# Will this change to a Trainium2 kernel pass its check?

The kernel runs 4 model parts in a row (moonenc, mixerb, ret350, qwenmoe) on the 8 cores of one Trainium2 chip. It is written with Tile and Bass and kept as a source tree under src/, which a build step joins into one file. The check builds it, runs it in the instruction-level simulator with the race detector on, and compares the outputs with a reference. The source before the change passes.

## The change

~~~diff
--- a/src/qwenmoe/attention.py
+++ b/src/qwenmoe/attention.py
@@ -1,44 +1,72 @@
 from src.common import vectors
 from src.common.base import ACT, ALU, AX, BF16, F32
 from src.qwenmoe.config import HEADS, TOKENS
-BLOCKS = ((0, 0), (1, 0), (1, 1))
-def scores(k, h):
-    nc, qT, kT = k.nc, k.buf("qw.qT"), k.buf("qw.kT")
-    rows = slice(64 * h, 64 * (h + 1))
-    ps = k.bank(3 + h, (128, 2, TOKENS), F32)
-    for j in range(2):
-        n, own = 128 * (j + 1), slice(128 * j, 128 * (j + 1))
+TURNS = ((0, 0), (1, 0), (1, 1))
+TILES = [(h, j) for h in range(HEADS) for j in range(2)]
+NAMES = ("scored", "topped", "lit", "scaled", "turned", "copied0", "copied1", "mixed", "out")
+class Attention:
+    def __init__(self, k):
+        self.k, self.nc = k, k.nc
+        self.qT, self.kT, self.v, self.top, self.sum, self.p, self.pT, self.mixT = (k.buf("qw." + n) for n in ("qT", "kT", "v", "max", "sum", "p", "pT", "mixT"))
+        self.ident, self.mask = k.buf("ident"), k.buf("qw.mask")
+        self.scores = [k.bank(b, (128, TOKENS), F32) for b in (2, 3, 4, 7)]
+        self.flat, self.out = ([k.bank(b + h, s, d) for h in range(HEADS)] for b, s, d in ((5, (128, 3, 128), BF16), (0, (128, TOKENS), F32)))
+        self.sem = {n: k.signal("qwen_" + n) for n in NAMES}
+    def done(self):
+        lists = {
+            ("scored", 4): [self.qT, self.kT, self.mask],
+            ("topped", 4): self.scores,
+            ("lit", 4): [*self.scores, self.top],
+            ("scaled", 4): [self.p, self.sum],
+            ("turned", 2): [self.p, self.ident],
+            ("copied0", 1): [self.flat[0], self.pT],
+            ("copied1", 1): [self.flat[1], self.pT],
+            ("mixed", 2): [self.v, self.pT],
+            ("out", 2): [*self.out, self.mixT, self.k.buf("columns")],
+        }
+        return {(self.sem[n], count): [t[:] for t in tiles] for (n, count), tiles in lists.items()}
+    def score(self, i, h, j):
+        nc, ps, n, own = self.nc, self.scores[i], 128 * (j + 1), slice(128 * j, 128 * (j + 1))
+        rows = slice(64 * h, 64 * (h + 1))
         for s in range(2):
-            nc.tensor.matmul(ps[:, j, 0:n], lhsT=qT[rows, s, own], rhs=kT[rows, s, 0:n], start=s == 0, stop=False, skip_group_check=True)
-        nc.tensor.matmul(ps[:, j, own], lhsT=k.buf("ident")[:], rhs=k.buf("qw.mask")[:], start=False, stop=True, skip_group_check=True)
-        nc.vector.tensor_reduce(k.buf("qw.max")[:, h, j : j + 1], ps[:, j, 0:n], axis=AX.X, op=ALU.max, negate=True)
-    return ps
-def weights(k, h, ps):
-    nc, p, total = k.nc, k.buf("qw.p"), k.buf("qw.sum")
-    for j in range(2):
-        n = 128 * (j + 1)
-        nc.scalar.activation(p[:, h, j, 0:n], ps[:, j, 0:n], ACT.Exp, bias=k.buf("qw.max")[:, h, j : j + 1], accum_out=total[:, h, j : j + 1])
-    nc.vector.reciprocal(total[:, h, :], total[:, h, :])
-    for j in range(2):
-        n = 128 * (j + 1)
-        nc.vector.tensor_scalar(p[:, h, j, 0:n], p[:, h, j, 0:n], total[:, h, j : j + 1], None, op0=ALU.mult)
-def mixed(k, h):
-    nc, p, pT, v = k.nc, k.buf("qw.p"), k.buf("qw.pT"), k.buf("qw.v")
-    ps = k.bank(5 + h, (128, 3, 128), BF16)
-    for b, (j, i) in enumerate(BLOCKS):
-        nc.tensor.transpose(ps[:, b, :], p[:, h, j, 128 * i : 128 * (i + 1)], k.buf("ident")[:])
-    nc.vector.tensor_copy(pT[:, h], ps[:])
-    out = k.bank(h, (128, TOKENS), F32)
-    cols = slice(128 * h, 128 * (h + 1))
-    nc.tensor.matmul(out[:], lhsT=v[:, 0, cols], rhs=pT[:, h, 0:2].rearrange("p b t -> p (b t)"), start=True, stop=False, skip_group_check=True)
-    nc.tensor.matmul(out[:, 128:], lhsT=v[:, 1, cols], rhs=pT[:, h, 2], start=False, stop=True, skip_group_check=True)
-    nc.scalar.activation(k.buf("qw.mixT")[:, h], out[:], ACT.Identity, bias=vectors.columns(k, "qwenmoe_b_v")[:, h : h + 1])
+            nc.tensor.matmul(ps[:, 0:n], lhsT=self.qT[rows, s, own], rhs=self.kT[rows, s, 0:n], start=s == 0, stop=False, skip_group_check=True)
+        nc.tensor.matmul(ps[:, own], lhsT=self.ident[:], rhs=self.mask[:], start=False, stop=True, skip_group_check=True).then_inc(self.sem["scored"], 1)
+        nc.vector.wait_ge(self.sem["scored"], i + 1)
+        nc.vector.tensor_reduce(self.top[:, h, j : j + 1], ps[:, 0:n], axis=AX.X, op=ALU.max, negate=True).then_inc(self.sem["topped"], 1)
+        nc.scalar.wait_ge(self.sem["topped"], i + 1)
+        nc.scalar.activation(self.p[:, h, j, 0:n], ps[:, 0:n], ACT.Exp, bias=self.top[:, h, j : j + 1], accum_out=self.sum[:, h, j : j + 1]).then_inc(self.sem["lit"], 1)
+    def scale(self, h):
+        nc = self.nc
+        nc.vector.wait_ge(self.sem["lit"], 2 * (h + 1))
+        nc.vector.reciprocal(self.sum[:, h, :], self.sum[:, h, :])
+        for j in range(2):
+            p = self.p[:, h, j, 0 : 128 * (j + 1)]
+            nc.vector.tensor_scalar(p, p, self.sum[:, h, j : j + 1], None, op0=ALU.mult).then_inc(self.sem["scaled"], 1)
+    def turn(self, h):
+        nc = self.nc
+        nc.tensor.wait_ge(self.sem["scaled"], 2 * (h + 1))
+        for b, (j, i) in enumerate(TURNS):
+            last = nc.tensor.transpose(self.flat[h][:, b, :], self.p[:, h, j, 128 * i : 128 * (i + 1)], self.ident[:])
+        last.then_inc(self.sem["turned"], 1)
+        engine, copy = ((nc.scalar, nc.scalar.copy), (nc.vector, nc.vector.tensor_copy))[h]
+        engine.wait_ge(self.sem["turned"], h + 1)
+        copy(self.pT[:, h], self.flat[h][:]).then_inc(self.sem[f"copied{h}"], 1)
+    def mix(self, h):
+        nc, out, cols = self.nc, self.out[h], slice(128 * h, 128 * (h + 1))
+        nc.tensor.wait_ge(self.sem[f"copied{h}"], 1)
+        nc.tensor.matmul(out[:], lhsT=self.v[:, 0, cols], rhs=self.pT[:, h, 0:2].rearrange("p b t -> p (b t)"), start=True, stop=False, skip_group_check=True)
+        nc.tensor.matmul(out[:, 128:], lhsT=self.v[:, 1, cols], rhs=self.pT[:, h, 2], start=False, stop=True, skip_group_check=True).then_inc(self.sem["mixed"], 1)
+        nc.scalar.wait_ge(self.sem["mixed"], h + 1)
+        bias = vectors.columns(self.k, "qwenmoe_b_v")[:, h : h + 1]
+        nc.scalar.activation(self.mixT[:, h], out[:], ACT.Identity, bias=bias).then_inc(self.sem["out"], 1)
 def emit(k):
-    ps = [scores(k, h) for h in range(HEADS)]
-    for h in range(HEADS):
-        weights(k, h, ps[h])
-    for h in range(HEADS):
-        mixed(k, h)
+    a = Attention(k)
+    with k.tc.tile_critical(name="qwen_attention", done=a.done()):
+        for i, (h, j) in enumerate(TILES):
+            a.score(i, h, j)
+        for step in (a.scale, a.turn, a.mix):
+            for h in range(HEADS):
+                step(h)
     flat = lambda n: k.buf(n)[:].rearrange("p h t -> p (h t)")
     k.exchange.gather(k.buf("qw.mixall")[:].rearrange("p r h t -> p r (h t)"), flat("qw.mixT"), "R p f -> S p R f")
 
--- a/src/ret350/retention.py
+++ b/src/ret350/retention.py
@@ -1,28 +1,39 @@
 from src.common.base import ALU, F32
 from src.common.kernel import LOG_EXP
-from src.common.matmul import accumulate
 from src.ret350.config import BLOCKS, HALF, KSCALE, TOKENS
+ORDER = (2, 3, 0, 1)
+OUT = ((2, ORDER[:2]), (3, ORDER[:2]), (0, ORDER), (1, ORDER))
+NAMES = ("fed", "faded", "mixed", "measured", "copied")
+def halves(t):
+    return t.rearrange("p (m u h) -> p u m h", u=2, h=2)
 def emit(k):
     nc = k.nc
-    qT, kT, v, pT, mix, stats = (k.buf("rt." + n) for n in ("qT", "kT", "v", "pT", "mix", "stats"))
-    parts = lambda t: t.rearrange("p (m u h) -> p u m h", u=2, h=2)
-    for u in (2, 3, 0, 1):
-        ps, fade = k.bank(u, (128, TOKENS), F32), k.buf("rt.fade")[:, u % 2, :]
-        own = slice(u, None, BLOCKS)
-        if u >= 2:
-            accumulate(nc, ps[:], [(kT[:, s, own], qT[:, s, :]) for s in range(2)])
-            nc.vector.scalar_tensor_tensor(pT[:, u, :], ps[:], KSCALE, fade, op0=ALU.mult, op1=ALU.mult)
-        else:
-            half = ps[:, 0 : TOKENS // 2]
-            accumulate(nc, half, [(kT[:, s, own], parts(qT[:, s, :])[:, 0]) for s in range(2)])
-            nc.vector.scalar_tensor_tensor(parts(pT[:, u, :])[:, 0], half.rearrange("p (m h) -> p m h", h=2), KSCALE, parts(fade)[:, 1], op0=ALU.mult, op1=ALU.mult)
+    qT, kT, v, pT, mix, stats, fade = (k.buf("rt." + n) for n in ("qT", "kT", "v", "pT", "mix", "stats", "fade"))
+    scores = {u: k.bank(u, (128, TOKENS), F32) for u in ORDER}
+    out = [k.bank(4 + u, (128, HALF), F32) for u in range(BLOCKS)]
+    fed, faded, mixed, measured, copied = (k.signal("ret_" + n) for n in NAMES)
+    done = {(fed, BLOCKS): [qT, kT], (faded, BLOCKS): [fade, *scores.values()], (mixed, BLOCKS): [pT, v], (measured, BLOCKS): [stats, *out], (copied, BLOCKS): [mix, *out]}
+    with k.tc.tile_critical(name="retention", done={key: [t[:] for t in tiles] for key, tiles in done.items()}):
+        for i, u in enumerate(ORDER):
+            for s in range(2):
+                q = qT[:, s, :] if u >= 2 else halves(qT[:, s, :])[:, 0]
+                ps = scores[u][:] if u >= 2 else scores[u][:, 0 : TOKENS // 2]
+                last = nc.tensor.matmul(ps, lhsT=kT[:, s, u::BLOCKS], rhs=q, start=s == 0, stop=s == 1)
+            last.then_inc(fed, 1)
+            nc.vector.wait_ge(fed, i + 1)
+            table = fade[:, u % 2, :]
+            args = (pT[:, u, :], ps, table) if u >= 2 else (halves(pT[:, u, :])[:, 0], ps.rearrange("p (m h) -> p m h", h=2), halves(table)[:, 1])
+            nc.vector.scalar_tensor_tensor(args[0], args[1], KSCALE, args[2], op0=ALU.mult, op1=ALU.mult).then_inc(faded, 1)
+        for i, (block, seen) in enumerate(OUT):
+            nc.tensor.wait_ge(faded, len(seen))
+            for n, u in enumerate(seen):
+                last = nc.tensor.matmul(out[block][:], lhsT=pT[:, u, block::BLOCKS], rhs=v[:, u, :], start=n == 0, stop=n == len(seen) - 1)
+            last.then_inc(mixed, 1)
+            nc.vector.wait_ge(mixed, i + 1)
+            nc.vector.bn_stats(stats[:, block, :], out[block][:]).then_inc(measured, 1)
+            nc.scalar.wait_ge(measured, i + 1)
+            nc.scalar.copy(mix[:, block, :], out[block][:]).then_inc(copied, 1)
     k.table(LOG_EXP)
-    for b, seen in ((1, (2, 3)), (0, (2, 3, 0, 1))):
-        ps = k.bank(4 + b, (128, 2, HALF), F32)
-        for h in range(2):
-            accumulate(nc, ps[:, h, :], [(pT[:, u, 2 * b + h :: BLOCKS], v[:, u, :]) for u in seen])
-            nc.vector.bn_stats(stats[:, 2 * b + h, :], ps[:, h, :])
-        nc.scalar.copy(mix[:, 2 * b : 2 * b + 2, :], ps[:])
     k.exchange.scatter(k.buf("rt.statsall")[:], stats[:], "R (S a) u c -> S (u a) R c")
     k.exchange.scatter(k.buf("rt.mixall")[:], mix[:], "R (S a) u c -> S (u a) R c")
     k.warm(14, 3)
~~~

## Review

The change rewrites attention.py and retention.py as two tile_critical blocks with hand-made semaphores. Where in src/ are signal, bank and warm defined, and which other kernels already use a critical block?

~~~text
$ grep -rnE 'tile_critical|\.signal\(|def signal|def bank|def warm|def buf|def table|wait_ge|then_inc' src
src/qwenmoe/start.py:3:def tables(k):
src/qwenmoe/plan.py:9:def bufs():
src/mixerb/plan.py:11:def bufs():
src/ret350/start.py:3:def tables(k):
src/ret350/plan.py:18:def bufs():
src/common/arena.py:53:    def bank(self, first, shape, dtype):
src/common/stream.py:48:        with self.tc.tile_critical(name="load_" + names[0].replace(".", "_"), done={(sem, DMA_INC * len(todo)): [self.arena.get(n)[:] for n in names]}) as section:
src/common/stream.py:50:                self.nc.sync.dma_start(out=dst, in_=src).then_inc(sem, DMA_INC)
src/common/mlp.py:20:    fed, summed, lit, over = (k.signal("mlp_" + n) for n in ("fed", "summed", "lit", "over"))
src/common/mlp.py:26:    with k.tc.tile_critical(name="mlp", done=done):
src/common/mlp.py:30:            last.then_inc(fed, 1)
src/common/mlp.py:37:                    nc.tensor.wait_ge(lit, ready)
src/common/mlp.py:40:        last.then_inc(over, 1)
src/common/mlp.py:48:        nc.scalar.wait_ge(fed, g + 1)
src/common/mlp.py:51:        nc.vector.wait_ge(fed, g + 1)
src/common/mlp.py:53:            nc.vector.wait_ge(lit, g - 1)
src/common/mlp.py:54:        nc.vector.tensor_tensor(src, ps[:], m.bias[:, part].unsqueeze(2).to_broadcast(list(ps.shape)), op=ALU.add).then_inc(summed, 1)
src/common/mlp.py:55:        nc.scalar.wait_ge(summed, g + 1)
src/common/mlp.py:56:    nc.scalar.activation(m.hidT[:, part, :], src, ACT.Gelu_apprx_tanh).then_inc(lit, 1)
src/common/consts.py:4:def bufs(first, last):
src/common/vectors.py:17:def bufs(first, last):
src/common/kernel.py:11:    def buf(self, name):
src/common/kernel.py:13:    def bank(self, first, shape, dtype):
src/common/kernel.py:15:    def table(self, name):
src/common/kernel.py:17:    def warm(self, n, bank):
src/moonenc/start.py:18:def tables(k):
src/moonenc/plan.py:9:def bufs():
src/moonenc/attention.py:14:        self.sem = {n: k.signal("attn_" + n) for n in NAMES}
src/moonenc/attention.py:21:            engine.wait_ge(self.sem[name], count)
src/moonenc/attention.py:30:        last.then_inc(self.sem["scored"], 1)
src/moonenc/attention.py:32:        nc.vector.tensor_reduce(self.qk[:, j, 0, HEAD:VPAD], s[:, :, 0:HALF], axis=AX.XY, op=ALU.max, negate=True).then_inc(self.sem["topped"], 1)
src/moonenc/attention.py:37:        heads.twice(nc, self.flat[:], self.qk[:, j, 0, :], self.ident).then_inc(self.sem["turned"], 1)
src/moonenc/attention.py:39:        nc.vector.tensor_copy(self.qmT[:, self.own(j)], self.flat[:]).then_inc(self.sem["copied"], 1)
src/moonenc/attention.py:50:        last.then_inc(self.sem["fed"], 1)
src/moonenc/attention.py:53:        nc.scalar.activation(self.pT[:, j, 384:TOKENS], ps[:, 1, 0:256], ACT.Exp, scale=SCALE).then_inc(self.sem["lit"], 1)
src/moonenc/attention.py:59:            last.then_inc(self.sem["mixed"], 1)
src/moonenc/attention.py:69:    with k.tc.tile_critical(name="attention", done=a.done()):
~~~

The printed list shows critical blocks in mlp.py, stream.py and moonenc/attention.py; no definition of signal appears, although def buf, def bank, def table and def warm stand in kernel.py lines 11 to 17. How does kernel.py define these, and where does k.signal come from?

~~~text
$ cat -n src/common/kernel.py | sed -n '1,60p'
1	from src.common.base import BF16, F32
2	from src.common.exchange import Exchange
3	from src.common.signals import Signals
4	LOG_EXP, GELU = "natural_log_exp_and_others", "gelu_apprx_tanh_and_others"
5	class Kernel:
6	    def __init__(self, tc, ins, outs, arena, stream):
7	        self.tc, self.nc = tc, tc.nc
8	        self.ins, self.outs = ins, outs
9	        self.arena, self.stream = arena, stream
10	        self.exchange, self.signal = Exchange(tc), Signals(tc)
11	    def buf(self, name):
12	        return self.arena.get(name)
13	    def bank(self, first, shape, dtype):
14	        return self.arena.bank(first, shape, dtype)
15	    def table(self, name):
16	        self.nc.scalar.preload_act_table_set(name)
17	    def warm(self, n, bank):
18	        zeros, ps = self.buf("zeros"), self.bank(bank, (128, 512), F32)
19	        for _ in range(n):
20	            self.nc.tensor.matmul(ps[:], lhsT=zeros[:, 0:128], rhs=zeros[:], start=True, stop=True)
~~~

The printed list shows arena.py line 53 as the definition of bank with first, shape and dtype. How does arena.py place SBUF tiles and PSUM banks?

~~~text
$ cat -n src/common/arena.py | sed -n '1,80p'
1	from dataclasses import dataclass
2	from src.common.base import PSUM, nbytes
3	SBUF_BYTES = 205 * 1024
4	BANK_BYTES = 2048
5	BANKS = 8
6	ALIGN = 64
7	@dataclass(frozen=True)
8	class Buf:
9	    name: str
10	    shape: tuple
11	    dtype: object
12	    first: str
13	    last: str
14	    @property
15	    def size(self):
16	        n = nbytes(self.dtype)
17	        for d in self.shape[1:]:
18	            n *= d
19	        return -(-n // ALIGN) * ALIGN
20	def solve(bufs, stages):
21	    at = {s: i for i, s in enumerate(stages)}
22	    placed, offsets = [], {}
23	    for b in sorted(bufs, key=lambda b: (-b.size, at[b.first])):
24	        assert b.name not in offsets and at[b.first] <= at[b.last], b
25	        taken = sorted((o, o + p.size) for o, p in placed if at[p.first] <= at[b.last] and at[b.first] <= at[p.last])
26	        offset = 0
27	        for low, high in taken:
28	            if offset + b.size <= low:
29	                break
30	            offset = max(offset, high)
31	        placed.append((offset, b))
32	        offsets[b.name] = offset
33	    return offsets, max(o + p.size for o, p in placed)
34	class Arena:
35	    def __init__(self, tc, stack, bufs, stages):
36	        self.bufs = {b.name: b for b in bufs}
37	        self.stages = stages
38	        self.offsets, self.used = solve(bufs, stages)
39	        assert self.used <= SBUF_BYTES, f"the plan needs {self.used} of {SBUF_BYTES} bytes"
40	        self.sbuf = stack.enter_context(tc.tile_pool(name="arena", bufs=1))
41	        self.psum = stack.enter_context(tc.tile_pool(name="banks", bufs=1, space=PSUM))
42	        self.stage = stages[0]
43	        self.live, self.count = {}, 0
44	    def enter(self, stage):
45	        self.stage = stage
46	    def get(self, name):
47	        b, at = self.bufs[name], self.stages.index
48	        assert at(b.first) <= at(self.stage) <= at(b.last), f"{name} used in {self.stage}, planned {b.first}..{b.last}"
49	        if name not in self.live:
50	            tag = name.replace(".", "_")
51	            self.live[name] = self.sbuf.tile(list(b.shape), b.dtype, name=tag, tag=tag, offset=self.offsets[name])
52	        return self.live[name]
53	    def bank(self, first, shape, dtype):
54	        self.count += 1
55	        tag = f"bank{first}_{self.count}"
56	        return self.psum.tile(list(shape), dtype, name=tag, tag=tag, offset=first * BANK_BYTES)
~~~

The printed lines show Kernel.signal is a Signals object and bank() makes a new tile per call at first times 2048. They do not show whether two vector instructions inside a critical block, such as reciprocal then tensor_scalar on qw.sum, are ordered by engine order alone. Which lines of docs/ treat same-engine order, critical blocks and the race detector?

~~~text
$ grep -rnE 'same engine|same-engine|in order|in-order|tile_critical|race detector' docs
(library or docs, not printed)
~~~

The docs search points to 02-vector-engine.md lines 325 to 355; line 325 treats a read of what the Vector instruction just before it wrote, with no semaphore between. scale() puts reciprocal on qw.sum and tensor_scalar with it as the scalar back to back. What exactly do those lines say of that pair?

~~~text
$ cat -n docs/trainium-docs/engines/02-vector-engine.md | sed -n '305,362p'
(library or docs, not printed)
~~~

The docs search points to 02-tile.md line 118 on, where Tile is said to add no waits between the instructions of a critical section's body, also where they share an engine. What does the page say of done, of entry waits and of what a section releases to later instructions?

~~~text
$ cat -n docs/trainium-docs/programming-models/02-tile.md | sed -n '110,180p'
(library or docs, not printed)
~~~

02-vector-engine.md line 325 reports a measurement on trn2 in the default relaxed ordering mode: a [P,1] result of tensor_reduce, used as the per-partition scalar of the next Vector instruction with no semaphore between, was read stale. 02-tile.md says Tile adds no waits between the instructions of a body, also where they share an engine. Whether the simulator or race detector reports the Vector reciprocal to tensor_scalar pair on qw.sum stays open. Which lines in the library speak of a race within one engine, an unordered pair of the same engine, or engine in-flight writes?

~~~text
$ grep -rnE '(same|one|own|single) engine.*(race|order|wait|semaphore|pipeline|in flight)|RaceCondition\(|read.after.write|program.order' lib/concourse
(library or docs, not printed)
~~~

Which raw library kernels put a wait or drain between two Vector operations because the second reads what the first wrote?

~~~text
$ grep -rnE 'vector\.(drain|wait_ge)|RAW|race detector' lib/concourse/kernels
(library or docs, not printed)
~~~

The readers behind both bodies are open as well: after its block retention calls two scatters, of stats and mix, and attention a gather of qw.mixT. How does exchange.py issue these, and does it use its own semaphores or critical sections?

~~~text
$ cat -n src/common/exchange.py | sed -n '1,60p'
1	from src.common.base import ALL_CORES
2	class Exchange:
3	    def __init__(self, tc):
4	        self.tc, self.block = tc, None
5	    def meet(self, outs, sems):
6	        self.leave()
7	        self.block = self.tc.collective(replica_groups=ALL_CORES, shared_outs=list(outs), sems=sems)
8	        self.cc = self.block.__enter__()
9	        self.free = list(self.cc.sems)
10	    def leave(self):
11	        if self.block is not None:
12	            self.block.__exit__(None, None, None)
13	            self.block = None
14	    def _send(self, out, src, sizes, **pattern):
15	        arrived = self.free.pop(0)
16	        inc = self.cc.remote_dma_broadcast_einops(out, src, remote_sem=arrived, sizes=sizes, **pattern)
17	        self.cc.wait_inc(arrived, inc, acquire=[out])
18	    def gather(self, out, src, pattern, **sizes):
19	        self._send(out, src, sizes, repeat=pattern)
20	    def scatter(self, out, src, pattern, **sizes):
21	        self._send(out, src, sizes, rearrange=pattern)
~~~

exchange.py sends through a Tile collective and names the receiving buffer in acquire=, so this side likely closes. Open is the Vector pair on qw.sum. The library search pointed to ring_reducescatter.py lines 565 and 581, where Vector waits on vector_internal_sem. Does raw code there wait on Vector's own increments?

~~~text
$ cat -n lib/concourse/kernels/custom_comms/ring_reducescatter.py | sed -n '548,606p'
(library or docs, not printed)
~~~

Yes: ring_reducescatter.py lines 557 to 587 have Vector signal its own semaphore and wait for it before reading tmp_buf. The changed scale() has no such wait between reciprocal and tensor_scalar on qw.sum. The detector's Rust code was not seen.

## Verdict

1. The change puts retention and attention into tile_critical bodies with done maps; 02-tile.md says Tile then adds no waits between the instructions of a body, also where they share an engine. Before, Tile ordered these accesses.
2. Main risk: scale(h) runs nc.vector.reciprocal into qw.sum[:, h, :], then at once tensor_scalar with qw.sum[:, h, j] as pointer scalar. No increment or wait lies between; wait_ge(lit) stands ahead of both. 02-vector-engine.md line 325 reports stale reads, measured on trn2 in the default relaxed ordering mode, where a tensor_reduce result was the next Vector instruction's scalar with no semaphore between; here reciprocal is the writer. ring_reducescatter.py lines 557 to 587 have Vector wait on its own semaphore. This likely fires.
3. Banks: retention uses 0-3 for scores and 4-7 for outputs; attention uses 2, 3, 4, 7, then 5, 6, then 0, 1. Within each body they are distinct. Entry waits come from Tile (02-tile.md, what Tile does).
4. Counts: each semaphore has one incrementing engine in the diff; the listed totals match: four scored, topped, lit and scaled, two turned, mixed and out, one per copy; retention four each.
5. Queues: Tensor, Vector and Scalar wait on work issued earlier in the step order, so no cycle shows.
6. Readers: exchange.py sends through Tile; done lists stats, mix and mixT.
7. Open: where accum_out's increment lands, and the detector's Rust rule. The pair in step 2 likely gives a data race.

Forecast: data race.

## The check

~~~text
tile_stack_moonenc_mixerb_ret350_qwenmoe.py: 51 modules, 1415 lines
E   concourse.bass_interp.WorkerRaceCondition: Worker process crashed during simulation: 1 (exit code 1), 2 (exit code 1), 3 (exit code 1), 4 (exit code 1), 5 (exit code 1), 6 (exit code 1), 7 (exit code 1), 8 (exit code 1)
E   Worker 1 raised bass_rust.RaceCondition: Single-core race (core 0)
E   READ(qw_sum_3569) without proper synchronization with prior op WRITE(qw_sum_3569) which is DVE instruction #164, but this READ is only synchronized with DVE instructions through #161.
E   Prior Instruction I-3612 : DVE Reciprocal wait:S[qwen_lit]>=2 out=[dt.float32@qw_sum_3569_set:[[4, 128], [1, 2]]] in=[dt.float32@qw_sum_3569_set:[[4, 128], [1, 2]]]  layer=timed_kernel/qw.attn
E   Current Instruction I-3613 : DVE TensorScalarPtr out=[dt.bfloat16@qw_p_3570_set:[[1024, 128], [1, 128]]] in=[dt.bfloat16@qw_p_3570_set:[[1024, 128], [1, 128]], dt.float32@qw_sum_3569_set:[[4, 128], [1, 1]]] op0=AluOpType.mult reverse0=False op1=AluOpType.bypass reverse1=False apply_transpose=False is_tensor_scalar_addr=False is_scalar_tensor_tensor=False is_tensor_tensor_scan=False negate_second_output=False  update:S[qwen_scaled]++1 layer=timed_kernel/qw.attn
E   Prior WRITE AP: PhysicalAccessPattern(ap=[[4, 128], [1, 2]], offset=0, dtype=dt.float32, dynamic_ap_info=None, memref='qw_sum_3569', memsetref='qw_sum_3569_set', shape_register=None, bass_ap=None)
E   Current READ AP: PhysicalAccessPattern(ap=[[4, 128], [1, 1]], offset=0, dtype=dt.float32, dynamic_ap_info=None, memref='qw_sum_3569', memsetref='qw_sum_3569_set', shape_register=None, bass_ap=None)
E   Shadow view of prior WRITE:2124
E   Shadow view of current READ:2117
E   Prior Instruction Traceback:
E     File "test_sim_stack_moonenc_mixerb_ret350_qwenmoe.py", line 1161, in test_tile_stack_moonenc_mixerb_ret350_qwenmoe
E       _rtest()
E     File "test_sim_stack_moonenc_mixerb_ret350_qwenmoe.py", line 867, in test_tile_stack_moonenc_mixerb_ret350_qwenmoe
E       _ret = tile_stack_moonenc_mixerb_ret350_qwenmoe_kernel(tc, ins, outs)
E     File "src/main.py:8, in tile_stack_moonenc_mixerb_ret350_qwenmoe_kernel
E       schedule__run(tc, stack, {name: whole(t) for name, t in ins.items()}, [whole(t) for t in outs])
E     File "src/schedule.py:86, in schedule__run
E       step()
E     File "src/schedule.py:73, in <lambda>
E       out["qw.attn"] = [lambda: store(0, 0, 5), lambda: store(1, 0, 5), lambda: store(2, 128, 4), lambda: qwenmoe_attention__emit(k)]
E     File "src/qwenmoe/attention.py:69, in qwenmoe_attention__emit
E       step(h)
E     File "src/qwenmoe/attention.py:41, in scale
E       nc.vector.reciprocal(self.sum[:, h, :], self.sum[:, h, :])
E   Current Instruction Traceback:
E     File "test_sim_stack_moonenc_mixerb_ret350_qwenmoe.py", line 1161, in test_tile_stack_moonenc_mixerb_ret350_qwenmoe
E       _rtest()
E     File "test_sim_stack_moonenc_mixerb_ret350_qwenmoe.py", line 867, in test_tile_stack_moonenc_mixerb_ret350_qwenmoe
E       _ret = tile_stack_moonenc_mixerb_ret350_qwenmoe_kernel(tc, ins, outs)
E     File "src/main.py:8, in tile_stack_moonenc_mixerb_ret350_qwenmoe_kernel
E       schedule__run(tc, stack, {name: whole(t) for name, t in ins.items()}, [whole(t) for t in outs])
E     File "src/schedule.py:86, in schedule__run
E       step()
E     File "src/schedule.py:73, in <lambda>
E       out["qw.attn"] = [lambda: store(0, 0, 5), lambda: store(1, 0, 5), lambda: store(2, 128, 4), lambda: qwenmoe_attention__emit(k)]
E     File "src/qwenmoe/attention.py:69, in qwenmoe_attention__emit
E       step(h)
E     File "src/qwenmoe/attention.py:44, in scale
E       nc.vector.tensor_scalar(p, p, self.sum[:, h, j : j + 1], None, op0=common_base__ALU.mult).then_inc(self.sem["scaled"], 1)
E   caused by RuntimeError: in instruction I-3613: OpDebugInfo(OpDebugInfoData { op_name: None, tensorizer_id: None, filename: Some("tile_stack_moonenc_mixerb_ret350_qwenmoe.py"), lineno: Some(913), bass_funcname: Some("qwenmoe_attention__Attention.scale"), kernel_name: Some("test_tile_stack_moonenc_mixerb_ret350_qwenmoe:timed_kernel/qw.attn"), 
E   (The other workers' errors are in this exception's `raised`, and on stderr.)
1 failed
~~~

## Finding the cause

Yes, the check reports the pair as a race: TensorScalarPtr I-3613 reads qw_sum while Vector is synchronized only through instruction 161 and the Reciprocal I-3612 is 164. This patch adds a semaphore between the two, counted per head. Does the changed kernel then pass, or does another unordered pair remain?

The message names a single-core race on core 0 in qw.attn: a read of qw_sum by TensorScalarPtr I-3613 (attention.py line 44) without synchronization with the Reciprocal I-3612 (line 41) that writes it. Both run on DVE back to back. The only wait is wait_ge(qwen_lit, 2), ahead of the reciprocal; the reciprocal increments nothing, so the reader knows Vector only through #161 and the write is #164. In the old attention.py Tile ordered ordinary code; 02-tile.md says it adds no waits between the instructions of a critical body, also where they share an engine. The change moved the pair into tile_critical in scale() without a semaphore. The patch gives each head one increment after reciprocal and a Vector wait for h + 1 before its tensor_scalar.

~~~diff
--- a/src/qwenmoe/attention.py
+++ b/src/qwenmoe/attention.py
@@ -3,7 +3,7 @@
 from src.qwenmoe.config import HEADS, TOKENS
 TURNS = ((0, 0), (1, 0), (1, 1))
 TILES = [(h, j) for h in range(HEADS) for j in range(2)]
-NAMES = ("scored", "topped", "lit", "scaled", "turned", "copied0", "copied1", "mixed", "out")
+NAMES = ("scored", "topped", "lit", "inverted", "scaled", "turned", "copied0", "copied1", "mixed", "out")
 class Attention:
     def __init__(self, k):
         self.k, self.nc = k, k.nc
@@ -17,6 +17,7 @@
             ("scored", 4): [self.qT, self.kT, self.mask],
             ("topped", 4): self.scores,
             ("lit", 4): [*self.scores, self.top],
+            ("inverted", 2): [self.sum],
             ("scaled", 4): [self.p, self.sum],
             ("turned", 2): [self.p, self.ident],
             ("copied0", 1): [self.flat[0], self.pT],
@@ -38,7 +39,8 @@
     def scale(self, h):
         nc = self.nc
         nc.vector.wait_ge(self.sem["lit"], 2 * (h + 1))
-        nc.vector.reciprocal(self.sum[:, h, :], self.sum[:, h, :])
+        nc.vector.reciprocal(self.sum[:, h, :], self.sum[:, h, :]).then_inc(self.sem["inverted"], 1)
+        nc.vector.wait_ge(self.sem["inverted"], h + 1)
         for j in range(2):
             p = self.p[:, h, j, 0 : 128 * (j + 1)]
             nc.vector.tensor_scalar(p, p, self.sum[:, h, j : j + 1], None, op0=ALU.mult).then_inc(self.sem["scaled"], 1)
~~~

The race on qw_sum should go away and the check likely passes. The new semaphore rises by one per head, two in all, as listed in done, and Vector waits on its own earlier reciprocal, so no cycle arises. A further race elsewhere in the bodies is the remaining risk.

~~~text
tile_stack_moonenc_mixerb_ret350_qwenmoe.py: 51 modules, 1417 lines
Relative error of output 0 in the simulator: 4.237e-03
Relative error of output 1 in the simulator: 5.106e-03
Relative error of output 2 in the simulator: 7.607e-03
Relative error of output 3 in the simulator: 8.337e-03
1 passed
~~~

The fix was run again with one part left out at a time (lines of the changed kernel):
- src/qwenmoe/attention.py:6: needed; without it: E   KeyError: 'inverted'
- src/qwenmoe/attention.py:20: not needed, the check passes without it.
- src/qwenmoe/attention.py:41: needed; without it: E   concourse.bass_interp.WorkerRaceCondition: Worker process crashed during simulation: 1 (exit code 1), 2 (exit code 1), 3 (exit code 1), 4 (exit code 1), 5 (exit code 1), 6 (exit code 1), 7 (exit c

What is left of the fix, which passes:

~~~diff
--- a/src/qwenmoe/attention.py
+++ b/src/qwenmoe/attention.py
@@ -3,7 +3,7 @@
 from src.qwenmoe.config import HEADS, TOKENS
 TURNS = ((0, 0), (1, 0), (1, 1))
 TILES = [(h, j) for h in range(HEADS) for j in range(2)]
-NAMES = ("scored", "topped", "lit", "scaled", "turned", "copied0", "copied1", "mixed", "out")
+NAMES = ("scored", "topped", "lit", "inverted", "scaled", "turned", "copied0", "copied1", "mixed", "out")
 class Attention:
     def __init__(self, k):
         self.k, self.nc = k, k.nc
@@ -38,7 +38,8 @@
     def scale(self, h):
         nc = self.nc
         nc.vector.wait_ge(self.sem["lit"], 2 * (h + 1))
-        nc.vector.reciprocal(self.sum[:, h, :], self.sum[:, h, :])
+        nc.vector.reciprocal(self.sum[:, h, :], self.sum[:, h, :]).then_inc(self.sem["inverted"], 1)
+        nc.vector.wait_ge(self.sem["inverted"], h + 1)
         for j in range(2):
             p = self.p[:, h, j, 0 : 128 * (j + 1)]
             nc.vector.tensor_scalar(p, p, self.sum[:, h, j : j + 1], None, op0=ALU.mult).then_inc(self.sem["scaled"], 1)
~~~

## Why

In src/qwenmoe/attention.py the change moved the softmax scaling into a tile_critical body. In scale(), reciprocal writes qw.sum and tensor_scalar then reads it, both on DVE. The wait on qwen_lit stood ahead of the reciprocal, which incremented nothing. 02-tile.md states that Tile adds no waits between the instructions of such a body, also where they share an engine. The check raised RaceCondition: the read was synchronized with DVE only through #161, while the write was #164. With the reciprocal incrementing inverted and Vector waiting for h + 1, the check passed, also without the added done entry.

In these runs, the reciprocal and tensor_scalar on qw.sum passed as ordinary Tile code and in the critical body with inverted between them, and failed in that body with nothing between them.

Read before the verdict: src/common/kernel.py:1-60, src/common/arena.py:1-80, docs/trainium-docs/engines/02-vector-engine.md:305-362, docs/trainium-docs/programming-models/02-tile.md:110-180, src/common/exchange.py:1-60, lib/concourse/kernels/custom_comms/ring_reducescatter.py:548-606.
